# Will this change to a Trainium2 kernel pass its check?

The kernel runs 3 model parts in a row (stable3, qwenmoe, mobilellm) on the 8 cores of one Trainium2 chip. It is written with Tile and Bass and kept as a source tree under src/, which a build step joins into one file. The check builds it, runs it in the instruction-level simulator with the race detector on, and compares the outputs with a reference. The source before the change passes.

## The change

~~~diff
--- a/src/common/arena.py
+++ b/src/common/arena.py
@@ -3,7 +3,7 @@
 from src.common.kit import BF16, F32
 FIXED = {
     "tab32": ([128, WIDTH], F32), "tab16": ([128, WIDTH], BF16), "place": ([128, 4, 96], BF16), "minus_half": ([128, 12], F32),
-    "stat": ([128, 64], F32), "x_all": ([96, 2560], BF16), "vec1": ([128, 2, 20], BF16), "vec1f": ([128, 2, 20], F32),
+    "stat": ([128, 64], F32), "x_all": ([96, 2560], BF16), "vec_in": ([10, 512], BF16), "rows": ([128, 512], BF16), "gates_in": ([96, 3], BF16), "vec1f": ([128, 2, 20], F32),
     "hid1": ([128, 7, 96], BF16), "y0": ([128, 512], BF16), "gain2": ([128, 512], BF16), "gates": ([128, 3, 96], F32),
     "hid2": ([128, 12, 96], BF16), "part_a": ([96, 1152], BF16), "part_o": ([96, 1408], BF16),
     "got_a": ([96, 1152], BF16), "got_o": ([96, 1408], BF16), "y1a": ([96, 384], BF16), "y1b": ([64, 448], BF16), "y0r": ([32, 512], BF16),
@@ -21,11 +21,11 @@
     },
     "high": {
         "got1": (0, [96, 2048], BF16), "h2": (4096, [128, 512], BF16), "h2_all": (5120, [96, 2048], BF16), "ht2": (9216, [128, 16, 96], BF16),
-        "silu2": (12288, [128, 2, 288], F32), "tmp2": (14592, [128, 288], F32), "sq2": (15744, [128, 512], F32), "place32": (17792, [128, 4, 96], F32),
+        "silu2": (12288, [128, 2, 288], F32), "tmp2": (14592, [128, 288], F32), "sq2": (15744, [128, 512], F32), "place32": (17792, [128, 4, 96], F32), "turn_parts": (9216, [128, 2, 128], F32),
         "gotf": (0, [48, 8, 144], BF16), "gq": (5120, [48, 1922], BF16), "out0": (9216, [96, 2560], BF16), "out1": (14336, [96, 2048], BF16),
     },
 }
-RING = 96 * 1024
+RING = 120 * 1024
 def size_of(shape, dtype):
     n = 4 if dtype == F32 else 2
     for d in shape[1:]:
--- a/src/common/consts.py
+++ b/src/common/consts.py
@@ -1,5 +1,4 @@
 import numpy as np
-from src.common.kit import BF16, F32, ds
 WIDTHS = {"ident": 128, "eighth": 96, "same32": 128, "ones": 128, "fold12": 32, "fold6": 128, "spread4": 128,
           "lift": 128, "own6": 6}
 AT, WIDTH = {}, 0
@@ -27,32 +26,8 @@
     for n in range(4):
         cols.append((p // 32 == n) & (r < 12) & (c == 42 + r // 6 * 48 + r % 6))
     return np.ascontiguousarray(np.concatenate(cols, axis=1).astype(np.float32))
-def setup(kit):
-    nc, ins, mem = kit.nc, kit.ins, kit.mem
-    src = kit.table = nc.inline_tensor(table(), name="table")
-    nc.gpsimd.memset(mem["minus_half"][:], -0.5)
-    nc.scalar.dma_start(out=mem["tab32"][:], in_=src[:, 0:WIDTH])
-    for i, name in enumerate(("stable3_g_m", "stable3_b_m")):
-        nc.scalar.dma_start(out=mem["vec1"][:, i, :].rearrange("p (c j) -> p c j", j=4),
-                            in_=ins[name].rearrange("(c p j) -> p c j", p=128, j=4))
-    nc.vector.tensor_copy(out=mem["tab16"][:], in_=mem["tab32"][:])
-    nc.vector.tensor_copy(out=mem["vec1f"][:], in_=mem["vec1"][:])
-    kit.c32 = {n: mem["tab32"][:, a:a + WIDTHS[n]] for n, a in AT.items()}
-    kit.c16 = {n: mem["tab16"][:, a:a + WIDTHS[n]] for n, a in AT.items()}
-def late_setup(kit):
-    nc, ins, mem, bank = kit.nc, kit.ins, kit.mem, kit.mem.bank
-    core = nc.scalar.partition_id()
-    nc.scalar.dma_start(out=mem["place32"][:], in_=kit.table[:, WIDTH:].rearrange("p (n c) -> p n c", n=4)[:, :, ds(42 - core * 6, 96)])
-    nc.gpsimd.tensor_copy(out=mem["place"][:], in_=mem["place32"][:])
-    g = mem["gain2"]
-    with kit.tc.tile_pool(name="late", bufs=1) as pool:
-        raw = pool.tile([4, 512], BF16, name="g2raw")
-        nc.scalar.dma_start(out=raw[:], in_=ins["qwenmoe_g_m"].rearrange("(n f) -> n f", n=4))
-        nc.tensor.matmul(bank[0][:], lhsT=kit.c16["spread4"][:4, :], rhs=raw[:], start=True, stop=True)
-        nc.scalar.copy(out=g[:], in_=bank[0][:])
-        gates = pool.tile([96, 3], BF16, name="gates_in")
-        nc.scalar.dma_start(out=gates[:], in_=ins["qwenmoe_gates"][:, :])
-        for e in range(3):
-            nc.tensor.matmul(bank[1][:, 96 * e:96 * e + 96], lhsT=gates[:, e:e + 1].broadcast_to([96, 128]), rhs=kit.c16["ident"][:96, 0:96], start=True, stop=True)
-        nc.vector.tensor_copy(out=mem["gates"][:].rearrange("p e t -> p (e t)"), in_=bank[1][:, 0:288])
+def embed(kit):
+    kit.table = kit.nc.inline_tensor(table(), name="table")
+    kit.c32 = {n: kit.mem["tab32"][:, a:a + WIDTHS[n]] for n, a in AT.items()}
+    kit.c16 = {n: kit.mem["tab16"][:, a:a + WIDTHS[n]] for n, a in AT.items()}
 
--- a/src/common/exchange.py
+++ b/src/common/exchange.py
@@ -1,7 +1,10 @@
 from src.common.kit import CORES, F32
 ALL = [list(range(CORES))]
+def _open(kit, dst):
+    kit.exchanges = getattr(kit, "exchanges", 0) + 1
+    return kit.tc.collective(replica_groups=ALL, shared_outs=[dst[:]], sems=1, stream=f"x{kit.exchanges}")
 def rows_to_owners(kit, dst, src):
-    with kit.tc.collective(replica_groups=ALL, shared_outs=[dst[:]], sems=1) as cc:
+    with _open(kit, dst) as cc:
         (came,) = cc.sems
         n = 0
         for half in range(2):
@@ -9,7 +12,7 @@
             n += cc.remote_dma_broadcast_einops(dst[rows, :], src[rows, :], remote_sem=came, rearrange="R (S t) n -> S (R t) n", sizes={"t": 6})
         cc.wait_inc(came, n, acquire=[dst[:]])
 def rows_to_all(kit, dst, src, blocks, width, first=0):
-    with kit.tc.collective(replica_groups=ALL, shared_outs=[dst[:]], sems=1) as cc:
+    with _open(kit, dst) as cc:
         (came,) = cc.sems
         n = 0
         for b in range(blocks):
@@ -19,22 +22,22 @@
                                                     remote_sem=came, repeat="R t n -> S (R t) n")
         cc.wait_inc(came, n, acquire=[dst[:]])
 def features_to_owners(kit, dst, src, width):
-    with kit.tc.collective(replica_groups=ALL, shared_outs=[dst[:]], sems=1) as cc:
+    with _open(kit, dst) as cc:
         (came,) = cc.sems
         n = cc.remote_dma_broadcast_einops(dst[:], src[0:48, :], remote_sem=came, rearrange="R q (S n) -> S q R n", sizes={"n": width})
         cc.wait_inc(came, n, acquire=[dst[:]])
 def sequences_to_owners(kit, dst, src):
-    with kit.tc.collective(replica_groups=ALL, shared_outs=[dst[:]], sems=1) as cc:
+    with _open(kit, dst) as cc:
         (came,) = cc.sems
         n = cc.remote_dma_broadcast_einops(dst[:].bitcast(F32), src[:].bitcast(F32), remote_sem=came, rearrange="R (S t) n -> S (R t) n", sizes={"t": 6})
         cc.wait_inc(came, n, acquire=[dst[:]])
 def slots_to_all(kit, dst, src):
-    with kit.tc.collective(replica_groups=ALL, shared_outs=[dst[:]], sems=1) as cc:
+    with _open(kit, dst) as cc:
         (came,) = cc.sems
         n = cc.remote_dma_broadcast_einops(dst[:], src[:], remote_sem=came, repeat="R p f -> S p R f")
         cc.wait_inc(came, n, acquire=[dst[:]])
 def slots_to_owners(kit, dst, src):
-    with kit.tc.collective(replica_groups=ALL, shared_outs=[dst[:]], sems=1) as cc:
+    with _open(kit, dst) as cc:
         (came,) = cc.sems
         n = cc.remote_dma_broadcast_einops(dst[:], src[:], remote_sem=came, rearrange="R p (S f) -> S p R f", sizes={"S": 8})
         cc.wait_inc(came, n, acquire=[dst[:]])
--- /dev/null
+++ b/src/common/vectors.py
@@ -0,0 +1,59 @@
+from src.common.consts import WIDTH
+from src.common.kit import ALU, ds
+from src.common.lines import section
+SPREAD, TURN, GATES = 0, 1, 2
+def load(kit):
+    nc, ins, mem, small = kit.nc, kit.ins, kit.mem, kit.lines["small"]
+    rows = mem["rows"]
+    for dst, src in (
+        (rows[0:4, 0:512], ins["qwenmoe_g_m"].rearrange("(n f) -> n f", n=4)),
+        (rows[32:41, 0:128], ins["mobilellm_g_m"].rearrange("(k p) -> k p", p=128)),
+        (rows[64:65, 0:144], ins["mobilellm_g_a"].rearrange("(o f) -> o f", o=1)),
+        (rows[96:97, 0:32], ins["mobilellm_cos"][:, :]),
+        (rows[96:97, 32:64], ins["mobilellm_sin"][:, :]),
+        (mem["gates_in"][:], ins["qwenmoe_gates"][:, :]),
+    ):
+        small.inc(nc.scalar.dma_start(out=dst, in_=src), 16)
+    core = nc.gpsimd.partition_id()
+    placed = kit.table[:, WIDTH:].rearrange("p (n c) -> p n c", n=4)[:, :, ds(42 - core * 6, 96)]
+    kit.lines["place"].inc(nc.gpsimd.dma_start(out=mem["place32"][:], in_=placed), 16)
+def spread(kit):
+    nc, mem, lines = kit.nc, kit.mem, kit.lines
+    pe, act, dve, pool = (lines[n] for n in ("pe", "act", "dve", "pool"))
+    rows, c16, c32, bank = mem["rows"], kit.c16, kit.c32, mem.bank
+    with section(kit, "vectors") as sec:
+        lines["small"].wait(nc.tensor, lines["small"].total)
+        first = pe.inc(nc.tensor.matmul(bank[SPREAD][:], lhsT=c16["spread4"][:4, :], rhs=rows[0:4, 0:512], start=True, stop=True))
+        one = c16["own6"][64:65, 3:4]
+        nc.tensor.matmul(bank[TURN][:, 64:65], lhsT=rows[64:65, 0:128], rhs=one, start=True, stop=True)
+        nc.tensor.matmul(bank[TURN][:16, 65:66], lhsT=rows[64:65, 128:144], rhs=one, start=True, stop=True)
+        nc.tensor.matmul(bank[TURN][:, 66:75], lhsT=rows[32:41, 0:128], rhs=c16["ident"][32:41, 32:41], start=True, stop=True)
+        second = pe.inc(nc.tensor.matmul(bank[TURN][:, 0:64], lhsT=c16["ones"][96:97, :], rhs=rows[96:97, 0:64], start=True, stop=True))
+        for e in range(3):
+            mm = nc.tensor.matmul(bank[GATES][:, 96 * e:96 * e + 96], lhsT=mem["gates_in"][:, e:e + 1].broadcast_to([96, 128]),
+                                  rhs=c16["ident"][:96, 0:96], start=True, stop=True)
+        third = pe.inc(mm)
+        pe.wait(nc.scalar, first)
+        act.inc(nc.scalar.copy(out=mem["gain2"][:], in_=bank[SPREAD][:]))
+        pe.wait(nc.vector, second)
+        parts = mem["turn_parts"]
+        for k, name in enumerate(("ident", "lift")):
+            angle = bank[TURN][:, 32 * k:32 * k + 32].rearrange("p (o f) -> p o f", o=1).broadcast_to([128, 4, 32])
+            made = nc.vector.tensor_tensor(out=parts[:, k].rearrange("p (n f) -> p n f", n=4), in0=c32[name].rearrange("p (n f) -> p n f", n=4),
+                                           in1=angle, op=ALU.mult)
+        made = dve.inc(made)
+        nc.vector.tensor_copy(out=mem["ga"][:, 0:1], in_=bank[TURN][:, 64:65])
+        nc.vector.tensor_copy(out=mem["ga"][:16, 1:2], in_=bank[TURN][:16, 65:66])
+        nc.vector.tensor_copy(out=mem["gm"][:], in_=bank[TURN][:, 66:75])
+        dve.wait(nc.vector, made)
+        dve.inc(nc.vector.tensor_tensor(out=mem["turn"][:], in0=parts[:, 0], in1=parts[:, 1], op=ALU.add))
+        pe.wait(nc.scalar, third)
+        act.inc(nc.scalar.copy(out=mem["gates"][:].rearrange("p e t -> p (e t)"), in_=bank[GATES][:, 0:288]))
+        lines["place"].wait(nc.scalar, 16)
+        act.inc(nc.scalar.copy(out=mem["place"][:], in_=mem["place32"][:]))
+        for line in (act, dve):
+            for name in ("rows", "gates_in", "gain2", "turn", "turn_parts", "ga", "gm", "gates", "place", "place32", "tab16", "tab32"):
+                sec.ends(line, line.total, mem[name])
+            for b in (SPREAD, TURN, GATES):
+                sec.ends(line, line.total, bank[b])
+
--- a/src/mobilellm/setup.py
+++ /dev/null
@@ -1,28 +0,0 @@
-from src.common.kit import ALU, BF16, F32
-def run(kit):
-    nc, ins, mem, bank = kit.nc, kit.ins, kit.mem, kit.mem.bank
-    nc.gpsimd.memset(mem["sparse"][:], 0.0)
-    nc.gpsimd.memset(mem["kt"][:], 0.0)
-    with kit.tc.tile_pool(name="mo_setup", bufs=1) as pool:
-        ones = pool.tile([1, 128], BF16, name="ones_row")
-        nc.vector.memset(ones[:], 1.0)
-        both = pool.tile([1, 64], BF16, name="angles")
-        nc.scalar.dma_start(out=both[:, 0:32], in_=ins["mobilellm_cos"][:, :])
-        nc.scalar.dma_start(out=both[:, 32:64], in_=ins["mobilellm_sin"][:, :])
-        nc.tensor.matmul(bank[7][:, 0:64], lhsT=ones[:], rhs=both[:], start=True, stop=True)
-        a = pool.tile([128, 2, 128], F32, name="turn_parts")
-        for k, name in enumerate(("ident", "lift")):
-            angle = bank[7][:, 32 * k:32 * k + 32].rearrange("p (o f) -> p o f", o=1).broadcast_to([128, 4, 32])
-            nc.vector.tensor_tensor(out=a[:, k].rearrange("p (n f) -> p n f", n=4), in0=kit.c32[name].rearrange("p (n f) -> p n f", n=4), in1=angle,
-                                    op=ALU.mult)
-        nc.vector.tensor_tensor(out=mem["turn"][:], in0=a[:, 0], in1=a[:, 1], op=ALU.add)
-        low = pool.tile([128, 2], BF16, name="ga_in")
-        nc.scalar.dma_start(out=low[:, 0:1], in_=ins["mobilellm_g_a"][0:128].rearrange("(p o) -> p o", o=1))
-        nc.scalar.dma_start(out=low[:16, 1:2], in_=ins["mobilellm_g_a"][128:144].rearrange("(p o) -> p o", o=1))
-        nc.vector.tensor_copy(out=mem["ga"][:, 0:1], in_=low[:, 0:1])
-        nc.vector.tensor_copy(out=mem["ga"][:16, 1:2], in_=low[:16, 1:2])
-        rows = pool.tile([9, 128], BF16, name="gm_in")
-        nc.scalar.dma_start(out=rows[:], in_=ins["mobilellm_g_m"].rearrange("(k p) -> k p", p=128))
-        nc.tensor.matmul(bank[7][:, 128:137], lhsT=rows[:], rhs=kit.c16["ident"][:9, 0:9], start=True, stop=True)
-        nc.vector.tensor_copy(out=mem["gm"][:], in_=bank[7][:, 128:137])
-
--- a/src/qwenmoe/layer.py
+++ b/src/qwenmoe/layer.py
@@ -5,6 +5,8 @@
     mem, lines = kit.mem, kit.lines
     with section(kit, "qwenmoe") as sec:
         kit.stream.issue(upto)
+        kit.lines["pool"].inc(kit.nc.gpsimd.memset(mem["sparse"][:], 0.0))
+        kit.lines["pool"].inc(kit.nc.gpsimd.memset(mem["kt"][:], 0.0))
         ready = flip.run(kit)
         down.seed(kit, DOWN_A, A)
         read, hid = [(0, lines["dve"].entry)] * 2, [lines["dve"].entry]
@@ -19,6 +21,8 @@
         done = down.matmuls(kit, "a", DOWN_A, A, hid[1:])
         counts = down.store(kit, "a", DOWN_A, A, done, mem["part_a"], 0)
         kit.stream.name_tensors(sec, "qw_gate00", upto)
+        for name in ("sparse", "kt"):
+            sec.ends(lines["pool"], lines["pool"].total, mem[name])
         for line, count in counts.items():
             for name in ("h2_all", "ht2", "silu2", "tmp2", "hid2", "gates", "part_a", "place", "y0", "tab16"):
                 sec.ends(line, count, mem[name])
--- a/src/schedule.py
+++ b/src/schedule.py
@@ -1,11 +1,10 @@
-from src.common import consts, exchange, outputs
+from src.common import consts, exchange, outputs, vectors
 from src.common.arena import Arena
 from src.common.kit import Kit
 from src.common.lines import Line
 from src.common.stream import Stream
 from src.mobilellm import attend, finish, keys, mlp, out, project, residual
 from src.mobilellm import config as mobilellm_config
-from src.mobilellm import setup as mobilellm_setup
 from src.qwenmoe import config as qwenmoe_config
 from src.qwenmoe import head
 from src.qwenmoe import layer as qwenmoe
@@ -21,16 +20,15 @@
     kit = Kit(tc, ins, outs)
     nc = kit.nc
     mem = kit.mem = Arena(nc)
-    kit.lines = {name: Line(tc, name) for name in ("xin", "pe", "act", "dve", "pool")}
+    kit.lines = {name: Line(tc, name) for name in ("xin", "tab", "vin", "small", "place", "pe", "act", "dve", "pool")}
     with mem.stack:
         kit.stream = Stream(kit, loads(ins))
-        consts.setup(kit)
+        consts.embed(kit)
         stable3.run(kit, "qw_up01")
         exchange.rows_to_owners(kit, mem["got1"], mem["part1"])
-        consts.late_setup(kit)
+        vectors.spread(kit)
         head.run(kit)
         exchange.rows_to_all(kit, mem["h2_all"], mem["h2"], 4, 512)
-        mobilellm_setup.run(kit)
         qwenmoe.run(kit, "mo_down")
         exchange.features_to_owners(kit, mem["gotf"], mem["part_a"], mobilellm_config.MINE)
         exchange.rows_to_owners(kit, mem["got_a"], mem["part_a"])
--- a/src/stable3/config.py
+++ b/src/stable3/config.py
@@ -5,6 +5,7 @@
 HID = [128] * 6 + [96]
 GATE, UP = (0, 1), (2, 3)
 FLIP = (4, 5, 6, 7)
+VEC = 0
 DOWN = (4, 5, 6, 7)
 MAIN = 2048
 PER_LOAD = 2
--- a/src/stable3/layer.py
+++ b/src/stable3/layer.py
@@ -1,24 +1,35 @@
+from src.common import vectors
+from src.common.consts import WIDTH
 from src.common.lines import section
 from src.stable3 import down, gate_up, norm
 def run(kit, upto):
     nc, mem, lines = kit.nc, kit.mem, kit.lines
     with section(kit, "stable3") as sec:
         kit.x_ready = lines["xin"].inc(nc.sync.dma_start(out=mem["x_all"][:], in_=kit.ins["stable3_x"][:, :]), 16)
+        lines["tab"].inc(nc.sync.dma_start(out=mem["tab32"][:], in_=kit.table[:, 0:WIDTH]), 16)
+        for i, name in enumerate(("stable3_g_m", "stable3_b_m")):
+            src = kit.ins[name].rearrange("(c f) -> c f", c=5)
+            lines["vin"].inc(nc.scalar.dma_start(out=mem["vec_in"][5 * i:5 * i + 5, :], in_=src), 16)
+        vectors.load(kit)
+        pool = lines["pool"]
+        pool.wait(nc.gpsimd, pool.inc(nc.gpsimd.memset(mem["minus_half"][:], -0.5)))
         kit.stream.issue("st_down3")
         std = norm.stats(kit)
-        ready = norm.flip(kit, std)
+        vec = norm.gains(kit)
+        ready = norm.flip(kit, std, vec)
         up_done = gate_up.matmuls(kit, ready)
         down.seed(kit)
         hid = gate_up.hidden(kit, up_done)
         done = down.matmuls(kit, hid)
         down.store(kit, done)
-        first, last = "st_gate0", "st_down3"
         kit.stream.issue(upto)
-        kit.stream.name_tensors(sec, first, upto)
-        for name in ("x_all", "stat", "z1", "ht1", "silu1", "hid1", "part1", "tab16", "vec1f", "minus_half"):
-            for line in ("act", "dve", "freed"):
-                sec.ends(lines[line], kit.stream.count_of(last) if line == "freed" else lines[line].total, mem[name])
-        for b in range(8):
-            for line in ("act", "dve"):
-                sec.ends(lines[line], lines[line].total, mem.bank[b])
+        kit.stream.name_tensors(sec, "st_gate0", upto)
+        for line in (lines["act"], lines["dve"]):
+            for name in ("x_all", "stat", "z1", "ht1", "silu1", "hid1", "part1", "tab16", "tab32", "vec_in", "vec1f", "minus_half"):
+                sec.ends(line, line.total, mem[name])
+            for b in range(8):
+                sec.ends(line, line.total, mem.bank[b])
+        for name in ("rows", "gates_in"):
+            sec.ends(lines["small"], lines["small"].total, mem[name])
+        sec.ends(lines["place"], 16, mem["place32"])
 
--- a/src/stable3/norm.py
+++ b/src/stable3/norm.py
@@ -1,5 +1,19 @@
 from src.common.kit import ACT, ALU, BF16
-from src.stable3.config import CHUNKS, FLIP, J
+from src.stable3.config import CHUNKS, FLIP, J, VEC
+def gains(kit):
+    nc, mem = kit.nc, kit.mem
+    pe, act, dve = kit.lines["pe"], kit.lines["act"], kit.lines["dve"]
+    kit.lines["tab"].wait(nc.scalar, 16)
+    kit.lines["vin"].wait(nc.tensor, 32)
+    act.wait(nc.tensor, act.inc(nc.scalar.copy(out=mem["tab16"][:], in_=mem["tab32"][:])))
+    ps = mem.bank[VEC][:].bitcast(BF16)
+    for j in range(J):
+        op = nc.tensor.transpose(ps[:, 10 * j:10 * j + 10], mem["vec_in"][:, j:512:J], kit.c16["ident"][:10, 0:10])
+    pe.wait(nc.scalar, pe.inc(op))
+    for v in range(2):
+        src = ps[:, 0:40].rearrange("p (j v c) -> p v c j", j=J, v=2)[:, v]
+        op = nc.scalar.copy(out=mem["vec1f"][:, v, :].rearrange("p (c j) -> p c j", j=J), in_=src)
+    return act.inc(op)
 def stats(kit):
     nc, dve, pool = kit.nc, kit.lines["dve"], kit.lines["pool"]
     x, st = kit.mem["x_all"], kit.mem["stat"]
@@ -13,7 +27,7 @@
     var = dve.inc(nc.vector.tensor_scalar(out=st[:96, 34:35], in0=st[:96, 33:34], scalar1=1e-6, scalar2=None, op0=ALU.add))
     dve.wait(nc.gpsimd, var)
     return pool.inc(nc.gpsimd.tensor_tensor(out=st[:96, 1:2], in0=st[:96, 34:35], in1=kit.mem["minus_half"][:96, 0:1], op=ALU.pow))
-def flip(kit, std):
+def flip(kit, std, vec_ready):
     nc, mem = kit.nc, kit.mem
     pe, dve, act = kit.lines["pe"], kit.lines["dve"], kit.lines["act"]
     x, z, st, ht, vec = mem["x_all"], mem["z1"], mem["stat"], mem["ht1"], mem["vec1f"]
@@ -31,6 +45,8 @@
         flipped = pe.inc(op)
         eng, line = ((nc.vector, dve), (nc.scalar, act))[c % 2]
         pe.wait(eng, flipped)
+        if c == 0:
+            act.wait(eng, vec_ready)
         for j in range(J):
             k = J * c + j
             src = ps[:, 96 * j:96 * j + 96]
~~~

## Review

The change moves constant loading into hand-ordered sections, enlarges RING and adds named streams for collectives. How does Arena place the fixed tiles, the ring and the low and high regions, and how many bytes does each region take?

~~~text
$ cat -n src/common/arena.py | sed -n '1,54p'
1	from contextlib import ExitStack
2	from src.common.consts import WIDTH
3	from src.common.kit import BF16, F32
4	FIXED = {
5	    "tab32": ([128, WIDTH], F32), "tab16": ([128, WIDTH], BF16), "place": ([128, 4, 96], BF16), "minus_half": ([128, 12], F32),
6	    "stat": ([128, 64], F32), "x_all": ([96, 2560], BF16), "vec1": ([128, 2, 20], BF16), "vec1f": ([128, 2, 20], F32),
7	    "hid1": ([128, 7, 96], BF16), "y0": ([128, 512], BF16), "gain2": ([128, 512], BF16), "gates": ([128, 3, 96], F32),
8	    "hid2": ([128, 12, 96], BF16), "part_a": ([96, 1152], BF16), "part_o": ([96, 1408], BF16),
9	    "got_a": ([96, 1152], BF16), "got_o": ([96, 1408], BF16), "y1a": ([96, 384], BF16), "y1b": ([64, 448], BF16), "y0r": ([32, 512], BF16),
10	    "xt": ([128, 2, 48], BF16), "xg": ([128, 2, 48], BF16), "sq3": ([128, 2, 48], F32), "ga": ([128, 2], F32), "turn": ([128, 128], BF16),
11	    "gm": ([128, 9], F32), "qk": ([128, 384], BF16), "v_new": ([32, 384], BF16), "qt": ([128, 3, 4, 6], BF16),
12	    "p": ([108, 193], F32), "pb": ([108, 193], BF16), "pt": ([96, 2, 108], BF16), "dg": ([108, 108], BF16), "pn": ([6, 108], BF16),
13	    "mt": ([128, 9, 6], BF16), "xt_own": ([128, 54], BF16), "x2": ([128, 54], F32), "sq4": ([128, 54], F32), "xg4": ([128, 54], F32),
14	    "r4": ([128, 6], F32), "h4": ([128, 54], BF16), "h4_all": ([128, 8, 54], BF16), "silu4": ([128, 144], F32), "hid4": ([128, 3, 48], BF16),
15	    "part4": ([128, 432], BF16), "got4": ([128, 8, 54], BF16), "y2t": ([128, 54], BF16), "y2": ([54, 128], BF16), "out2": ([54, 8, 128], BF16),
16	}
17	ZONES = {
18	    "low": {
19	        "z1": (0, [96, 2560], BF16), "ht1": (5120, [128, 20, 96], BF16), "silu1": (8960, [128, 672], F32), "part1": (11648, [96, 2048], BF16),
20	        "kt": (0, [128, 18, 194], BF16), "sparse": (7008, [128, 18 * 134], BF16), "pq": (11840, [48, 1922], BF16),
21	    },
22	    "high": {
23	        "got1": (0, [96, 2048], BF16), "h2": (4096, [128, 512], BF16), "h2_all": (5120, [96, 2048], BF16), "ht2": (9216, [128, 16, 96], BF16),
24	        "silu2": (12288, [128, 2, 288], F32), "tmp2": (14592, [128, 288], F32), "sq2": (15744, [128, 512], F32), "place32": (17792, [128, 4, 96], F32),
25	        "gotf": (0, [48, 8, 144], BF16), "gq": (5120, [48, 1922], BF16), "out0": (9216, [96, 2560], BF16), "out1": (14336, [96, 2048], BF16),
26	    },
27	}
28	RING = 96 * 1024
29	def size_of(shape, dtype):
30	    n = 4 if dtype == F32 else 2
31	    for d in shape[1:]:
32	        n *= d
33	    return -(-n // 32) * 32
34	class Arena:
35	    def __init__(self, nc):
36	        self.nc, self.stack, self.t = nc, ExitStack(), {}
37	        self.start = -(-nc.sbuf_base // 32) * 32
38	        at = 0
39	        for name, (shape, dtype) in FIXED.items():
40	            self.put(name, shape, dtype, at)
41	            at += size_of(shape, dtype)
42	        for uses in ZONES.values():
43	            for name, (offset, shape, dtype) in uses.items():
44	                self.put(name, shape, dtype, at + offset)
45	            at += max(offset + size_of(shape, dtype) for offset, shape, dtype in uses.values())
46	        self.ring_at = at
47	        self.total = at + RING
48	        self.fence = self.stack.enter_context(nc.sbuf_tensor("arena", [128, self.total // 2], BF16))
49	        self.bank = [self.stack.enter_context(nc.psum_tensor(f"bank{i}", [128, 512], F32)) for i in range(8)]
50	    def put(self, name, shape, dtype, at):
51	        self.t[name] = self.nc.alloc_sbuf_tensor_at(name, shape, dtype, offset=self.start + at)
52	        return self.t[name]
53	    def __getitem__(self, name):
54	        return self.t[name]
~~~

arena.py lines 17 to 27 place sparse at 7008 in low with 18*134*2 = 4824 bytes, so it ends at 11832, past the start of part1 at 11648; turn_parts at 9216 would lie on ht2. What do Line and section in lines.py guarantee at the start and end of a section?

~~~text
$ cat -n src/common/lines.py | sed -n '1,28p'
1	from contextlib import contextmanager
2	class Line:
3	    def __init__(self, tc, name):
4	        self.sem = tc.alloc_semaphore(name)
5	        self.name = name
6	        self.total = 0
7	        self.entry = 0
8	    def inc(self, inst, n=1):
9	        inst.then_inc(self.sem, n)
10	        self.total += n
11	        return self.total
12	    def wait(self, engine, count):
13	        engine.wait_ge(self.sem, count - self.entry)
14	class Section:
15	    def __init__(self):
16	        self.done = {}
17	    def ends(self, line, count, *tensors):
18	        self.done.setdefault((line.sem, count - line.entry), []).extend(t[:] for t in tensors)
19	@contextmanager
20	def section(kit, name):
21	    for line in kit.lines.values():
22	        line.entry = line.total
23	    sec = Section()
24	    with kit.tc.tile_critical(name=name, done=sec.done):
25	        yield sec
26	        for line in kit.lines.values():
27	            if line.total > line.entry:
28	                sec.done.setdefault((line.sem, line.total - line.entry), [])
~~~

lines.py line 13 subtracts each section's entry count. Which files and lines in docs describe tile_critical and its done argument?

~~~text
$ grep -rnE 'tile_critical|stream=|done=|shared_outs|cc\.sems' docs
(library or docs, not printed)
~~~

The search points to docs/trainium-docs/programming-models/02-tile.md, lines 118 to 160, on sections with and without done=. What must the keys list, and which waits does Tile add for tensors that one section leaves pending and a later section touches?

~~~text
$ cat -n docs/trainium-docs/programming-models/02-tile.md | sed -n '114,175p'
(library or docs, not printed)
~~~

The Tile page, lines 118 to 175, says that Tile orders aliases placed under different names at section edges, but leaves the order of matmuls from different row tiles on a shared PSUM bank to the kernel; vectors.spread writes one bank from partitions 64, 32 and 96. What do the pages say of row tiles sharing a bank?

~~~text
$ grep -rnE 'row tile|row-tile|row_tile|row group|tile_position' docs
(library or docs, not printed)
~~~

The norm code is where vec1f is used, bank VEC is written and gains returns the act count. In norm.py before the change, which waits precede each use of vec1f and each transpose, and which engines make z1?

~~~text
$ cat -n src/stable3/norm.py | sed -n '1,43p'
1	from src.common.kit import ACT, ALU, BF16
2	from src.stable3.config import CHUNKS, FLIP, J
3	def stats(kit):
4	    nc, dve, pool = kit.nc, kit.lines["dve"], kit.lines["pool"]
5	    x, st = kit.mem["x_all"], kit.mem["stat"]
6	    kit.lines["xin"].wait(nc.vector, kit.x_ready)
7	    for c in range(CHUNKS):
8	        last = nc.vector.bn_stats(out=st[:96, 2 + 6 * c:8 + 6 * c], in_=x[:, 512 * c:512 * c + 512])
9	    dve.wait(nc.vector, dve.inc(last))
10	    done = dve.inc(nc.vector.bn_aggr(out=st[:96, 32:34], in_=st[:96, 2:32]))
11	    dve.wait(nc.vector, done)
12	    nc.vector.tensor_scalar(out=st[:96, 0:1], in0=st[:96, 32:33], scalar1=0.0, scalar2=None, op0=ALU.add)
13	    var = dve.inc(nc.vector.tensor_scalar(out=st[:96, 34:35], in0=st[:96, 33:34], scalar1=1e-6, scalar2=None, op0=ALU.add))
14	    dve.wait(nc.gpsimd, var)
15	    return pool.inc(nc.gpsimd.tensor_tensor(out=st[:96, 1:2], in0=st[:96, 34:35], in1=kit.mem["minus_half"][:96, 0:1], op=ALU.pow))
16	def flip(kit, std):
17	    nc, mem = kit.nc, kit.mem
18	    pe, dve, act = kit.lines["pe"], kit.lines["dve"], kit.lines["act"]
19	    x, z, st, ht, vec = mem["x_all"], mem["z1"], mem["stat"], mem["ht1"], mem["vec1f"]
20	    ready = []
21	    kit.lines["pool"].wait(nc.vector, std)
22	    zs = [dve.inc(nc.vector.tensor_scalar(out=z[:, 512 * c:512 * c + 512], in0=x[:, 512 * c:512 * c + 512], scalar1=st[:96, 0:1],
23	                                          scalar2=st[:96, 1:2], op0=ALU.subtract, op1=ALU.mult)) for c in range(CHUNKS)]
24	    for c in range(CHUNKS):
25	        ps = mem.bank[FLIP[c % 4]][:].bitcast(BF16)
26	        dve.wait(nc.tensor, zs[c])
27	        if c == 4:
28	            ready[0][0].wait(nc.tensor, ready[0][1])
29	        for j in range(J):
30	            op = nc.tensor.transpose(ps[:, 96 * j:96 * j + 96], z[:, 512 * c + j:512 * c + 512:J], kit.c16["ident"][:96, 0:96])
31	        flipped = pe.inc(op)
32	        eng, line = ((nc.vector, dve), (nc.scalar, act))[c % 2]
33	        pe.wait(eng, flipped)
34	        for j in range(J):
35	            k = J * c + j
36	            src = ps[:, 96 * j:96 * j + 96]
37	            if line is dve:
38	                op = nc.vector.tensor_scalar(out=ht[:, k, :], in0=src, scalar1=vec[:, 0, k:k + 1], scalar2=vec[:, 1, k:k + 1],
39	                                             op0=ALU.mult, op1=ALU.add)
40	            else:
41	                op = nc.scalar.activation(out=ht[:, k, :], in_=src, func=ACT.Identity, scale=vec[:, 0, k:k + 1], bias=vec[:, 1, k:k + 1])
42	        ready.append((line, line.inc(op)))
43	    return ready
~~~

The tensor-engine page, line 433, points to docs/trainium-docs/memories/02-psum.md on collisions; norm.flip waits for vec_ready on c equal to 0, so on vector. What does the psum page say of row tiles writing one bank?

~~~text
$ cat -n docs/trainium-docs/memories/02-psum.md | sed -n '180,215p'
(library or docs, not printed)
~~~

Chunk 1 of norm.flip lets the scalar engine read vec1f that the scalar engine wrote in gains with no wait on vec_ready. The library's Python sources and stubs may say which matmul pairs count as a collision in the simulator. Which lines speak of row tiles or PSUM collisions in a bank?

~~~text
$ grep -rnE 'row.tiles?|bank collision|PSUM_COLLISION|same bank' lib/concourse
(library or docs, not printed)
~~~

The psum page, lines 187 to 206, does not let TensorE writes from different row tiles access one bank at once, and names PsumBankConflict; the library search points to lib/concourse/race_detector.pyi, lines 47 and 48. Which unordered pairs does the detector report, and how does it treat one engine's write followed by its read?

~~~text
$ cat -n lib/concourse/race_detector.pyi | sed -n '1,80p'
(library or docs, not printed)
~~~

The detector stub, lines 44 to 49, names different row tiles writing one bank. Sizes are also open: FIXED as changed sums to 45568, low 15744, high 19328 and RING 122880, so 203520 bytes per partition. What usable SBUF per partition do the pages give?

~~~text
$ grep -rnE '(192|208|207|224|256|24|28) ?Ki?B|2[048] ?MiB.*SBUF|sbuf_top|196,?608|212,?992|229,?376' docs/trainium-docs/memories
(library or docs, not printed)
~~~

The sbuf page, docs/trainium-docs/memories/01-sbuf.md, line 22, gives about 208 KiB usable, that is 212992 bytes against 203520 needed, so capacity alone does not refuse it. Bank VEC is 0, which gate_up.matmuls also writes, so its first matmul must follow the scalar copies out of that bank. In src/stable3/gate_up.py, which waits precede the first matmul into the GATE banks?

~~~text
$ cat -n src/stable3/gate_up.py | sed -n '1,44p'
1	from src.common.kit import ACT, ALU
2	from src.stable3.config import CHUNKS, GATE, HID, J, TILES, UP
3	def spot(mem, banks, m):
4	    return mem.bank[banks[m // 4]][:HID[m], 96 * (m % 4):96 * (m % 4) + 96]
5	def matmuls(kit, ht_ready):
6	    nc, mem, pe, stream = kit.nc, kit.mem, kit.lines["pe"], kit.stream
7	    up_done = []
8	    for c in range(CHUNKS):
9	        for name, banks in (("gate", GATE), ("up", UP)):
10	            load = f"st_{name}{c}"
11	            w = stream.wait(nc.tensor, load)
12	            if name == "gate":
13	                line, count = ht_ready[c]
14	                line.wait(nc.tensor, count)
15	            last = c == CHUNKS - 1
16	            pairs = [(j, m) for m in range(7) for j in range(J)] if last else [(j, m) for j in range(J) for m in range(7)]
17	            for i, (j, m) in enumerate(pairs):
18	                k = J * c + j
19	                at = 864 * j + 128 * m
20	                mm = nc.tensor.matmul(spot(mem, banks, m), lhsT=w[:, at:at + HID[m]], rhs=mem["ht1"][:, k, :],
21	                                      start=k == 0 and m % 4 == 0, stop=k == TILES - 1, skip_group_check=True)
22	                if i == len(pairs) - 1:
23	                    stream.free(mm, load)
24	                elif last and name == "up" and j == J - 1:
25	                    up_done.append(pe.inc(mm))
26	    return up_done
27	def hidden(kit, up_done):
28	    nc, mem = kit.nc, kit.mem
29	    act, dve, pe, freed = kit.lines["act"], kit.lines["dve"], kit.lines["pe"], kit.lines["freed"]
30	    s, hid = mem["silu1"], mem["hid1"]
31	    freed.wait(nc.scalar, kit.stream.count_of("st_gate4"))
32	    out = []
33	    for rows, tiles in ((128, (0, 4)), (128, (4, 6)), (96, (6, 7))):
34	        a, b = tiles
35	        bank, cols = a // 4, slice(96 * (a % 4), 96 * (a % 4) + 96 * (b - a))
36	        silu = act.inc(nc.scalar.activation(out=s[:rows, 96 * a:96 * b], in_=mem.bank[GATE[bank]][:rows, cols], func=ACT.Silu))
37	        act.wait(nc.vector, silu)
38	        if b == 4:
39	            pe.wait(nc.vector, up_done[3])
40	        else:
41	            freed.wait(nc.vector, kit.stream.count_of("st_up4"))
42	        dst = hid[:rows, a:b, :].rearrange("p m t -> p (m t)")
43	        out.append(dve.inc(nc.vector.tensor_tensor(out=dst, in0=s[:rows, 96 * a:96 * b], in1=mem.bank[UP[bank]][:rows, cols], op=ALU.mult)))
44	    return [out[0]] * 4 + [out[1]] * 2 + [out[2]]
~~~

gate_up.py lines 12 to 14 put the first GATE matmul behind ht_ready[0], which follows vec_ready, so bank 0 is closed. Two hazards stay unguarded: row tiles in bank TURN, and vec1f read by the scalar engine in chunk 1. Does the check report either?

## Verdict

1. The change replaces Tile-ordered setup with raw section bodies, moves kt and sparse memsets into qwenmoe, names exchange streams and enlarges RING.
2. Capacity: 45568 + 15744 + 19328 + 122880 = 203520 bytes, below about 208 KiB. Closed.
3. Bank 0: gate_up.py lines 12 to 14 wait for ht_ready[0], which follows vec_ready. Closed.
4. Aliases turn_parts with ht2 and sparse with part1: Tile orders aliases placed under different names at section edges (02-tile.md, lines 153 and 154). Closed.
5. The small and place waits subtract entry (lines.py line 13), and Tile adds the entry count of a listed semaphore back (02-tile.md, line 157). Closed.
6. Bank TURN: before, setup.py lines 12 and 26 used operands starting at partition 0. Now matmuls start at partitions 64, 32 and 96, three row tiles writing one bank with no wait or drain between them. race_detector.pyi lines 44 to 49 name this PsumBankConflict, a subclass of RaceCondition. This weighs most and likely fires.
7. vec1f: before, Tile ordered it. Now scalar writes it in gains and reads it in chunk 1 (norm.py line 41), while vec_ready is awaited for c equal to 0, on vector. The flipped wait does not include it. Likely a second race.
8. Open: the GpSimd place32 load and stream semaphores were not worked through; neither is likely to come first.
9. Outcome: data race.

Forecast: data race.

## The check

~~~text
tile_stack_stable3_qwenmoe_mobilellm.py: 31 modules, 1245 lines
E   concourse.bass_interp.WorkerRaceCondition: Worker process crashed during simulation: 1 (exit code 1), 2 (exit code 1), 3 (exit code 1), 4 (exit code 1), 5 (exit code 1), 6 (exit code 1), 7 (exit code 1), 8 (exit code 1)
E   Worker 1 raised bass_rust.RaceCondition: Single-core race (core 0)
E   READ(timed_kernel/vec1f_103) without proper synchronization with prior op WRITE(timed_kernel/vec1f_103) which is Activation instruction #11, but this READ is only synchronized with Activation instructions through #9.
E   Prior Instruction I-267 : ACT TensorCopy out=[dt.float32@timed_kernel/vec1f_103_set+20:[[40, 128], [1, 20]]] in=[dt.bfloat16@bank0_set+5:[[1024, 128], [1, 5], [10, 4]]]  update:S[act]++1 layer=timed_kernel
E   Current Instruction I-291 : ACT Activation wait:S[pe]>=3 out=[dt.bfloat16@timed_kernel/ht1_146_set+384:[[1920, 128], [1, 96]]] in=[dt.bfloat16@bank5_set:[[1024, 128], [1, 96]], dt.float32@timed_kernel/vec1f_103_set+24:[[40, 128], [1, 1]], dt.float32@timed_kernel/vec1f_103_set+4:[[40, 128], [1, 1]], 0] func=ActivationFunctionType.Identity  layer=timed_kernel
E   Prior WRITE AP: PhysicalAccessPattern(ap=[[40, 128], [1, 20]], offset=20, dtype=dt.float32, dynamic_ap_info=None, memref='timed_kernel/vec1f_103', memsetref='timed_kernel/vec1f_103_set', shape_register=None, bass_ap=None)
E   Current READ AP: PhysicalAccessPattern(ap=[[40, 128], [1, 1]], offset=24, dtype=dt.float32, dynamic_ap_info=None, memref='timed_kernel/vec1f_103', memsetref='timed_kernel/vec1f_103_set', shape_register=None, bass_ap=None)
E   Shadow view of prior WRITE:39
E   Shadow view of current READ:80
E   Prior Instruction Traceback:
E     File "test_sim_stack_stable3_qwenmoe_mobilellm.py", line 1161, in test_tile_stack_stable3_qwenmoe_mobilellm
E       _rtest()
E     File "test_sim_stack_stable3_qwenmoe_mobilellm.py", line 867, in test_tile_stack_stable3_qwenmoe_mobilellm
E       _ret = tile_stack_stable3_qwenmoe_mobilellm_kernel(tc, ins, outs)
E     File "src/main.py:6, in tile_stack_stable3_qwenmoe_mobilellm_kernel
E       schedule__run(tc, ins, outs)
E     File "src/schedule.py:27, in schedule__run
E       stable3_layer__run(kit, "qw_up01")
E     File "src/stable3/layer.py:18, in stable3_layer__run
E       vec = stable3_norm__gains(kit)
E     File "src/stable3/norm.py:15, in stable3_norm__gains
E       op = nc.scalar.copy(out=mem["vec1f"][:, v, :].rearrange("p (c j) -> p c j", j=stable3_config__J), in_=src)
E   Current Instruction Traceback:
E     File "test_sim_stack_stable3_qwenmoe_mobilellm.py", line 1161, in test_tile_stack_stable3_qwenmoe_mobilellm
E       _rtest()
E     File "test_sim_stack_stable3_qwenmoe_mobilellm.py", line 867, in test_tile_stack_stable3_qwenmoe_mobilellm
E       _ret = tile_stack_stable3_qwenmoe_mobilellm_kernel(tc, ins, outs)
E     File "src/main.py:6, in tile_stack_stable3_qwenmoe_mobilellm_kernel
E       schedule__run(tc, ins, outs)
E     File "src/schedule.py:27, in schedule__run
E       stable3_layer__run(kit, "qw_up01")
E     File "src/stable3/layer.py:19, in stable3_layer__run
E       ready = stable3_norm__flip(kit, std, vec)
E     File "src/stable3/norm.py:57, in stable3_norm__flip
E       op = nc.scalar.activation(out=ht[:, k, :], in_=src, func=common_kit__ACT.Identity, scale=vec[:, 0, k:k + 1], bias=vec[:, 1, k:k + 1])
E   caused by RuntimeError: in instruction I-291: OpDebugInfo(OpDebugInfoData { op_name: None, tensorizer_id: None, filename: Some("tile_stack_stable3_qwenmoe_mobilellm.py"), lineno: Some(1118), bass_funcname: Some("stable3_norm__flip"), kernel_name: Some("test_tile_stack_stable3_qwenmoe_mobilellm:timed_kernel"), 
E   (The other workers' errors are in this exception's `raised`, and on stderr.)
1 failed
~~~

## Finding the cause

The run answered that the scalar read of vec1f in chunk 1 is the reported race: READ synchronized through Activation #9, WRITE is #11; no row-tile report was printed. In the changed src/stable3/norm.py, which lines stand between the copy and the activation?

~~~text
$ cat -n src/stable3/norm.py | sed -n '1,60p'
1	from src.common.kit import ACT, ALU, BF16
2	from src.stable3.config import CHUNKS, FLIP, J, VEC
3	def gains(kit):
4	    nc, mem = kit.nc, kit.mem
5	    pe, act, dve = kit.lines["pe"], kit.lines["act"], kit.lines["dve"]
6	    kit.lines["tab"].wait(nc.scalar, 16)
7	    kit.lines["vin"].wait(nc.tensor, 32)
8	    act.wait(nc.tensor, act.inc(nc.scalar.copy(out=mem["tab16"][:], in_=mem["tab32"][:])))
9	    ps = mem.bank[VEC][:].bitcast(BF16)
10	    for j in range(J):
11	        op = nc.tensor.transpose(ps[:, 10 * j:10 * j + 10], mem["vec_in"][:, j:512:J], kit.c16["ident"][:10, 0:10])
12	    pe.wait(nc.scalar, pe.inc(op))
13	    for v in range(2):
14	        src = ps[:, 0:40].rearrange("p (j v c) -> p v c j", j=J, v=2)[:, v]
15	        op = nc.scalar.copy(out=mem["vec1f"][:, v, :].rearrange("p (c j) -> p c j", j=J), in_=src)
16	    return act.inc(op)
17	def stats(kit):
18	    nc, dve, pool = kit.nc, kit.lines["dve"], kit.lines["pool"]
19	    x, st = kit.mem["x_all"], kit.mem["stat"]
20	    kit.lines["xin"].wait(nc.vector, kit.x_ready)
21	    for c in range(CHUNKS):
22	        last = nc.vector.bn_stats(out=st[:96, 2 + 6 * c:8 + 6 * c], in_=x[:, 512 * c:512 * c + 512])
23	    dve.wait(nc.vector, dve.inc(last))
24	    done = dve.inc(nc.vector.bn_aggr(out=st[:96, 32:34], in_=st[:96, 2:32]))
25	    dve.wait(nc.vector, done)
26	    nc.vector.tensor_scalar(out=st[:96, 0:1], in0=st[:96, 32:33], scalar1=0.0, scalar2=None, op0=ALU.add)
27	    var = dve.inc(nc.vector.tensor_scalar(out=st[:96, 34:35], in0=st[:96, 33:34], scalar1=1e-6, scalar2=None, op0=ALU.add))
28	    dve.wait(nc.gpsimd, var)
29	    return pool.inc(nc.gpsimd.tensor_tensor(out=st[:96, 1:2], in0=st[:96, 34:35], in1=kit.mem["minus_half"][:96, 0:1], op=ALU.pow))
30	def flip(kit, std, vec_ready):
31	    nc, mem = kit.nc, kit.mem
32	    pe, dve, act = kit.lines["pe"], kit.lines["dve"], kit.lines["act"]
33	    x, z, st, ht, vec = mem["x_all"], mem["z1"], mem["stat"], mem["ht1"], mem["vec1f"]
34	    ready = []
35	    kit.lines["pool"].wait(nc.vector, std)
36	    zs = [dve.inc(nc.vector.tensor_scalar(out=z[:, 512 * c:512 * c + 512], in0=x[:, 512 * c:512 * c + 512], scalar1=st[:96, 0:1],
37	                                          scalar2=st[:96, 1:2], op0=ALU.subtract, op1=ALU.mult)) for c in range(CHUNKS)]
38	    for c in range(CHUNKS):
39	        ps = mem.bank[FLIP[c % 4]][:].bitcast(BF16)
40	        dve.wait(nc.tensor, zs[c])
41	        if c == 4:
42	            ready[0][0].wait(nc.tensor, ready[0][1])
43	        for j in range(J):
44	            op = nc.tensor.transpose(ps[:, 96 * j:96 * j + 96], z[:, 512 * c + j:512 * c + 512:J], kit.c16["ident"][:96, 0:96])
45	        flipped = pe.inc(op)
46	        eng, line = ((nc.vector, dve), (nc.scalar, act))[c % 2]
47	        pe.wait(eng, flipped)
48	        if c == 0:
49	            act.wait(eng, vec_ready)
50	        for j in range(J):
51	            k = J * c + j
52	            src = ps[:, 96 * j:96 * j + 96]
53	            if line is dve:
54	                op = nc.vector.tensor_scalar(out=ht[:, k, :], in0=src, scalar1=vec[:, 0, k:k + 1], scalar2=vec[:, 1, k:k + 1],
55	                                             op0=ALU.mult, op1=ALU.add)
56	            else:
57	                op = nc.scalar.activation(out=ht[:, k, :], in_=src, func=ACT.Identity, scale=vec[:, 0, k:k + 1], bias=vec[:, 1, k:k + 1])
58	        ready.append((line, line.inc(op)))
59	    return ready
~~~

The row tiles into bank TURN may be reported once the vec1f race is gone. What counts as two unordered row tiles in the tensor-engine page, docs/trainium-docs/engines/01-tensor-engine.md, lines 425 to 436?

~~~text
$ cat -n docs/trainium-docs/engines/01-tensor-engine.md | sed -n '425,437p'
(library or docs, not printed)
~~~

The matmuls concerned are in the new file. In src/common/vectors.py as it now stands, which waits and increments stand between the matmuls into bank TURN at partitions 64, 32 and 96?

~~~text
$ cat -n src/common/vectors.py | sed -n '19,58p'
19	    kit.lines["place"].inc(nc.gpsimd.dma_start(out=mem["place32"][:], in_=placed), 16)
20	def spread(kit):
21	    nc, mem, lines = kit.nc, kit.mem, kit.lines
22	    pe, act, dve, pool = (lines[n] for n in ("pe", "act", "dve", "pool"))
23	    rows, c16, c32, bank = mem["rows"], kit.c16, kit.c32, mem.bank
24	    with section(kit, "vectors") as sec:
25	        lines["small"].wait(nc.tensor, lines["small"].total)
26	        first = pe.inc(nc.tensor.matmul(bank[SPREAD][:], lhsT=c16["spread4"][:4, :], rhs=rows[0:4, 0:512], start=True, stop=True))
27	        one = c16["own6"][64:65, 3:4]
28	        nc.tensor.matmul(bank[TURN][:, 64:65], lhsT=rows[64:65, 0:128], rhs=one, start=True, stop=True)
29	        nc.tensor.matmul(bank[TURN][:16, 65:66], lhsT=rows[64:65, 128:144], rhs=one, start=True, stop=True)
30	        nc.tensor.matmul(bank[TURN][:, 66:75], lhsT=rows[32:41, 0:128], rhs=c16["ident"][32:41, 32:41], start=True, stop=True)
31	        second = pe.inc(nc.tensor.matmul(bank[TURN][:, 0:64], lhsT=c16["ones"][96:97, :], rhs=rows[96:97, 0:64], start=True, stop=True))
32	        for e in range(3):
33	            mm = nc.tensor.matmul(bank[GATES][:, 96 * e:96 * e + 96], lhsT=mem["gates_in"][:, e:e + 1].broadcast_to([96, 128]),
34	                                  rhs=c16["ident"][:96, 0:96], start=True, stop=True)
35	        third = pe.inc(mm)
36	        pe.wait(nc.scalar, first)
37	        act.inc(nc.scalar.copy(out=mem["gain2"][:], in_=bank[SPREAD][:]))
38	        pe.wait(nc.vector, second)
39	        parts = mem["turn_parts"]
40	        for k, name in enumerate(("ident", "lift")):
41	            angle = bank[TURN][:, 32 * k:32 * k + 32].rearrange("p (o f) -> p o f", o=1).broadcast_to([128, 4, 32])
42	            made = nc.vector.tensor_tensor(out=parts[:, k].rearrange("p (n f) -> p n f", n=4), in0=c32[name].rearrange("p (n f) -> p n f", n=4),
43	                                           in1=angle, op=ALU.mult)
44	        made = dve.inc(made)
45	        nc.vector.tensor_copy(out=mem["ga"][:, 0:1], in_=bank[TURN][:, 64:65])
46	        nc.vector.tensor_copy(out=mem["ga"][:16, 1:2], in_=bank[TURN][:16, 65:66])
47	        nc.vector.tensor_copy(out=mem["gm"][:], in_=bank[TURN][:, 66:75])
48	        dve.wait(nc.vector, made)
49	        dve.inc(nc.vector.tensor_tensor(out=mem["turn"][:], in0=parts[:, 0], in1=parts[:, 1], op=ALU.add))
50	        pe.wait(nc.scalar, third)
51	        act.inc(nc.scalar.copy(out=mem["gates"][:].rearrange("p e t -> p (e t)"), in_=bank[GATES][:, 0:288]))
52	        lines["place"].wait(nc.scalar, 16)
53	        act.inc(nc.scalar.copy(out=mem["place"][:], in_=mem["place32"][:]))
54	        for line in (act, dve):
55	            for name in ("rows", "gates_in", "gain2", "turn", "turn_parts", "ga", "gm", "gates", "place", "place32", "tab16", "tab32"):
56	                sec.ends(line, line.total, mem[name])
57	            for b in (SPREAD, TURN, GATES):
58	                sec.ends(line, line.total, bank[b])
~~~

The printed output was cut to one worker. Which error classes, tensors and PSUM reports does check.log name beyond vec1f?

~~~text
$ grep -rnE 'without proper|PsumBankConflict|raised |row tile|SemaphoreRace' check.log
510:E   Worker 1 raised bass_rust.RaceCondition: Single-core race (core 0)
511:E   READ(timed_kernel/vec1f_103) without proper synchronization with prior op WRITE(timed_kernel/vec1f_103) which is Activation instruction #11, but this READ is only synchronized with Activation instructions through #9.
~~~

The lines given from check.log name vec1f, for worker 1, and no row-tile report. The changed norm.py shows the guard at line 48 on c equal to 0, which picks the vector engine at line 46. Does the run pass once the scalar engine also waits for vec_ready?

The message names vec1f: I-267, the scalar copy at src/stable3/norm.py line 15, writes it as Activation instruction #11, and I-291, the scalar activation at line 57, reads it as scale and bias while synchronized only through #9. gains returns the act count of that copy as vec_ready. In flip, line 46 picks vector for even c and scalar for odd c, but line 48 admits the wait of line 49 only at c equal to 0, so vector waits and scalar does not. At c equal to 1 scalar has pe.wait at line 47, and the tensor engine by then has waited for the tab16 copy and for dve counts, not for the vec1f copies. Program order on the scalar engine did not count as synchronization for this pair. The change set this off by moving the write of vec1f into the section, on scalar, with a wait that vector reaches and scalar does not.

~~~diff
--- a/src/stable3/norm.py
+++ b/src/stable3/norm.py
@@ -45,7 +45,7 @@
         flipped = pe.inc(op)
         eng, line = ((nc.vector, dve), (nc.scalar, act))[c % 2]
         pe.wait(eng, flipped)
-        if c == 0:
+        if c < 2:
             act.wait(eng, vec_ready)
         for j in range(J):
             k = J * c + j
~~~

The vec1f race should go away, since both engines then wait for vec_ready before their first chunk. A further report is likely: PsumBankConflict on bank 1 from the matmuls of src/common/vectors.py lines 28 to 31, whose row tiles start at 64, 32 and 96 with no wait between them.

~~~text
tile_stack_stable3_qwenmoe_mobilellm.py: 31 modules, 1245 lines
E   concourse.bass_interp.WorkerRaceCondition: Worker process crashed during simulation: 1 (exit code 1), 2 (exit code 1), 3 (exit code 1), 4 (exit code 1), 5 (exit code 1), 6 (exit code 1), 7 (exit code 1), 8 (exit code 1)
E   Worker 1 raised bass_rust.PsumBankConflict: PSUM bank conflict (core 0): PE WRITE(bank1) and the earlier PE WRITE(bank1) both use PSUM bank 1, partitions 0-31, and nothing orders them: the earlier instruction is PE instruction #338 and engine PE is only synchronized with PE instructions through #336. PSUM collision: two Tensor Engine matmuls from different row tiles (stationary operands at SBUF partitions 64 and 32, tiling mode 32x128) write the same PSUM bank quadrant (partitions 0-127 and 0-127) without ordering. The PE array runs different row tiles of one tiling mode concurrently; on trn2 this is NRT error 1004 (PSUM_COLLISION) at 4 or more fp32 columns per matmul and silently wrong sums at 1-2 columns. Order the two with a semaphore wait, or put them on different banks. (neuron-cc's scheduler fences such pairs, in a pass concourse does not run; Tile serializes the accesses to each PSUM bank.)
E   Prior Instruction I-741 :  PE Matmult out=[dt.float32@bank1_set+64:[[512, 128], [1, 1]]] in=[dt.bfloat16@timed_kernel/tab16_95_set+58627:[[902, 1], [1, 1]], dt.bfloat16@timed_kernel/rows_101_set+32768:[[512, 1], [1, 128]]] start_tensor_calc=True stop_tensor_calc=True tile_size=(32, 128) tile_position=(64, 0)  layer=timed_kernel
E   Current Instruction I-743 :  PE Matmult out=[dt.float32@bank1_set+66:[[512, 128], [1, 9]]] in=[dt.bfloat16@timed_kernel/tab16_95_set+28896:[[902, 9], [1, 9]], dt.bfloat16@timed_kernel/rows_101_set+16384:[[512, 9], [1, 128]]] start_tensor_calc=True stop_tensor_calc=True tile_size=(32, 128) tile_position=(32, 0)  layer=timed_kernel
E   Prior WRITE AP: PhysicalAccessPattern(ap=[[512, 128], [1, 1]], offset=64, dtype=dt.float32, dynamic_ap_info=None, memref='bank1', memsetref='bank1_set', shape_register=None, bass_ap=None)
E   Current WRITE AP: PhysicalAccessPattern(ap=[[512, 128], [1, 9]], offset=66, dtype=dt.float32, dynamic_ap_info=None, memref='bank1', memsetref='bank1_set', shape_register=None, bass_ap=None)
E   Prior Instruction Traceback:
E     File "test_sim_stack_stable3_qwenmoe_mobilellm.py", line 1161, in test_tile_stack_stable3_qwenmoe_mobilellm
E       _rtest()
E     File "test_sim_stack_stable3_qwenmoe_mobilellm.py", line 867, in test_tile_stack_stable3_qwenmoe_mobilellm
E       _ret = tile_stack_stable3_qwenmoe_mobilellm_kernel(tc, ins, outs)
E     File "src/main.py:6, in tile_stack_stable3_qwenmoe_mobilellm_kernel
E       schedule__run(tc, ins, outs)
E     File "src/schedule.py:29, in schedule__run
E       common_vectors__spread(kit)
E     File "src/common/vectors.py:28, in common_vectors__spread
E       nc.tensor.matmul(bank[common_vectors__TURN][:, 64:65], lhsT=rows[64:65, 0:128], rhs=one, start=True, stop=True)
E   Current Instruction Traceback:
E     File "test_sim_stack_stable3_qwenmoe_mobilellm.py", line 1161, in test_tile_stack_stable3_qwenmoe_mobilellm
E       _rtest()
E     File "test_sim_stack_stable3_qwenmoe_mobilellm.py", line 867, in test_tile_stack_stable3_qwenmoe_mobilellm
E       _ret = tile_stack_stable3_qwenmoe_mobilellm_kernel(tc, ins, outs)
E     File "src/main.py:6, in tile_stack_stable3_qwenmoe_mobilellm_kernel
E       schedule__run(tc, ins, outs)
E     File "src/schedule.py:29, in schedule__run
E       common_vectors__spread(kit)
E     File "src/common/vectors.py:30, in common_vectors__spread
E       nc.tensor.matmul(bank[common_vectors__TURN][:, 66:75], lhsT=rows[32:41, 0:128], rhs=c16["ident"][32:41, 32:41], start=True, stop=True)
E   (The other workers' errors are in this exception's `raised`, and on stderr.)
1 failed
~~~

The result answered that the vec1f report is gone and that PsumBankConflict now stands on bank 1, between I-741 at row tile 64 and I-743 at row tile 32. Is the check satisfied once waits also order tile 64 before 32 and 32 before 96?

The message names bank1: I-741 and I-743 in src/common/vectors.py write partitions 0 to 127 from stationary operands at SBUF partitions 64 and 32, in tiling mode 32x128, and the tensor engine is synchronized only through PE instruction #336 while the earlier write is #338. Lines 28 and 29 start at partition 64, line 30 at partition 32 and line 31 at partition 96, all into bank[TURN], with no increment or wait among them until line 31 increments pe. The section body is raw, and the order inside it is left to the kernel. Before the change src/mobilellm/setup.py used operands starting at partition 0. The change set this off with lines 28 to 31, which read the packed rows at these partitions. A wait after line 29 and one after line 30 order the pairs.

~~~diff
--- a/src/common/vectors.py
+++ b/src/common/vectors.py
@@ -26,8 +26,10 @@
         first = pe.inc(nc.tensor.matmul(bank[SPREAD][:], lhsT=c16["spread4"][:4, :], rhs=rows[0:4, 0:512], start=True, stop=True))
         one = c16["own6"][64:65, 3:4]
         nc.tensor.matmul(bank[TURN][:, 64:65], lhsT=rows[64:65, 0:128], rhs=one, start=True, stop=True)
-        nc.tensor.matmul(bank[TURN][:16, 65:66], lhsT=rows[64:65, 128:144], rhs=one, start=True, stop=True)
-        nc.tensor.matmul(bank[TURN][:, 66:75], lhsT=rows[32:41, 0:128], rhs=c16["ident"][32:41, 32:41], start=True, stop=True)
+        turned = pe.inc(nc.tensor.matmul(bank[TURN][:16, 65:66], lhsT=rows[64:65, 128:144], rhs=one, start=True, stop=True))
+        pe.wait(nc.tensor, turned)
+        turned = pe.inc(nc.tensor.matmul(bank[TURN][:, 66:75], lhsT=rows[32:41, 0:128], rhs=c16["ident"][32:41, 32:41], start=True, stop=True))
+        pe.wait(nc.tensor, turned)
         second = pe.inc(nc.tensor.matmul(bank[TURN][:, 0:64], lhsT=c16["ones"][96:97, :], rhs=rows[96:97, 0:64], start=True, stop=True))
         for e in range(3):
             mm = nc.tensor.matmul(bank[GATES][:, 96 * e:96 * e + 96], lhsT=mem["gates_in"][:, e:e + 1].broadcast_to([96, 128]),
~~~

The bank 1 conflict should go away, because each change of row tile in bank TURN then follows a wait on the completed matmul before it; the later counts come from pe.inc and shift by two. The check likely passes. What remains unproved is the GpSimd load of place32 and the exchanges on separate streams.

~~~text
tile_stack_stable3_qwenmoe_mobilellm.py: 31 modules, 1247 lines
Relative error of output 0 in the simulator: 3.066e-03
Relative error of output 1 in the simulator: 4.716e-03
Relative error of output 2 in the simulator: 6.282e-03
1 passed
~~~

The fix was run again with one part left out at a time (lines of the changed kernel):
- src/common/vectors.py:29: needed; without it: E   concourse.bass_interp.WorkerRaceCondition: Worker process crashed during simulation: 1 (exit code 1), 2 (exit code 1), 3 (exit code 1), 4 (exit code 1), 5 (exit code 1), 6 (exit code 1), 7 (exit c
- src/stable3/norm.py:48: needed; without it: E   concourse.bass_interp.WorkerRaceCondition: Worker process crashed during simulation: 1 (exit code 1), 2 (exit code 1), 4 (exit code 1), 5 (exit code 1), 6 (exit code 1), 7 (exit code 1), 8 (exit c

## Why

The change failed on two unordered pairs, each on one engine. In src/stable3/norm.py scalar writes vec1f at line 15 and reads it at line 57, but the wait on vec_ready stood at c equal to 0, which picks vector; the first run reported this RaceCondition. The first patch, c < 2, cured that pair and, as forecast, left bank 1: in src/common/vectors.py lines 28 and 30 write it from row tiles 64 and 32, reported as PsumBankConflict. With pe waits after lines 29 and 30 the check passed; leaving out either part brought back a WorkerRaceCondition. Both pe waits came together, so the runs do not isolate tiles 32 and 96. In these runs, program order on one engine left the two reported pairs unordered, and semaphore waits between them held.

Read before the verdict: src/common/arena.py:1-54, src/common/lines.py:1-28, docs/trainium-docs/programming-models/02-tile.md:114-175, src/stable3/norm.py:1-43, docs/trainium-docs/memories/02-psum.md:180-215, lib/concourse/race_detector.pyi:1-80, src/stable3/gate_up.py:1-44.
